# Will this change to a Trainium2 kernel pass its check?

The kernel runs 3 model parts in a row (dcn, ernie, nllbd) on the 8 cores of one Trainium2 chip. It is written with Tile and Bass and kept as a source tree under src/, which a build step joins into one file. The check builds it, runs it in the instruction-level simulator with the race detector on, and compares the outputs with a reference. The source before the change passes.

## The change

~~~diff
--- a/src/dcn/plan.py
+++ b/src/dcn/plan.py
@@ -32,9 +32,9 @@
     ("dcn.small", (128, 3, c.ROWS), F32, "dcn.d3", "dcn.d3"),
     ("dcn.yo", BLOCK, BF16, "dcn.d3", "late.mlp"),
     ("dcn.yp", (128, c.KT, 2 * c.NEXT), BF16, "dcn.load", "ernie.qkv"),
-    ("dcn.out0", (c.LEAD, c.HALF), BF16, "late.attn", "late.attn"),
-    ("dcn.out1", (c.NEXT, c.HALF), BF16, "late.attn", "late.attn"),
-    ("dcn.out2", (c.NEXT, c.HALF), BF16, "late.attn", "late.attn"),
+    ("dcn.out0", (c.LEAD, c.HALF), BF16, "late.attn", "late.mlp"),
+    ("dcn.out1", (c.NEXT, c.HALF), BF16, "late.attn", "late.mlp"),
+    ("dcn.out2", (c.NEXT, c.HALF), BF16, "late.attn", "late.mlp"),
 ]
 SHARED = ["dcn.x1p", "dcn.x2p", "dcn.h1p", "dcn.h2p", "dcn.stat.p", "dcn.yp"]
 def loads(ins, core):
--- a/src/schedule.py
+++ b/src/schedule.py
@@ -1,5 +1,4 @@
 from contextlib import ExitStack
-from itertools import islice
 from concourse import mybir
 from src.common import consts, norms, warm
 from src.common.arena import Arena
@@ -78,8 +77,8 @@
         steps(rest)
         store(k, 1, k.done2, k.y1, slice(192, 768))
         k.exchange.finish()
-FILL = {"mo": 3, "x1": 2, "pp": 3, "over": 4, "norm a": 2, "m0": 2, "y0": 2, "norm c": 1, "softmax 1": 1}
-FILL |= {"m1": 3, "y1": 2, "norm m": 1, "hid": 3, "y2": 1}
+FILL = {"mo": 3, "x1": 2, "pp": 3, "over": 4, "norm a": 2, "softmax 0": 2, "m0": 3, "y0": 2}
+FILL |= {"norm c": 1, "softmax 1": 1, "m1": 2, "y1": 1, "norm m": 1, "hid": 2, "y2": 1}
 def steps(work, n=None):
     for _ in work if n is None else range(n):
         if n is not None:
@@ -118,13 +117,11 @@
 def other_work(k, part):
     yield from attention.Attention(k, part, [0, 1], [2], [3]).steps()
     yield from oproj.run(k, part, [0, 1])
+    yield from dcn_out.send(k, [0, 1])
     norms.load_tables(k)
     oproj.peer(k, part, 2)
     yield
-    hidden = mlp.up(k, part, [(2, 3), (0, 1)])
-    yield from islice(hidden, 3)
-    yield from dcn_out.send(k, [0, 1])
-    yield from hidden
+    yield from mlp.up(k, part, [(2, 3), (0, 1)])
     yield from mlp.down(k, part, [[0, 1, 2, 3]] * 2)
     ernie_out.turn(k, part, [0, 1])
     k.done2 = ernie_out.send(k, part)
~~~

## Review

The change moves dcn_out.send ahead of mlp.up, alters FILL, and extends three dcn.out tiles to late.mlp. Which steps does src/schedule.py run?

~~~text
$ cat -n src/schedule.py | sed -n '1,80p'
1	from contextlib import ExitStack
2	from itertools import islice
3	from concourse import mybir
4	from src.common import consts, norms, warm
5	from src.common.arena import Arena
6	from src.common.exchange import Exchange
7	from src.common.kernel import Kernel
8	from src.common.pipeline import Pipes
9	from src.common.spmd import Core
10	from src.common.stream import CALM, SLOT, Stream
11	from src.dcn import config as dcn_config
12	from src.dcn import cross, deep, load, norm
13	from src.dcn import out as dcn_out
14	from src.dcn import plan as dcn_plan
15	from src.ernie import attention, mlp, oproj, qkv
16	from src.ernie import config as ernie_config
17	from src.ernie import out as ernie_out
18	from src.ernie import plan as ernie_plan
19	from src.ernie import tables as ernie_tables
20	from src.nllbd import config as nllbd_config
21	from src.nllbd import inputs, layer, memory
22	from src.nllbd import plan as nllbd_plan
23	from src.nllbd import tables as nllbd_tables
24	BF16 = mybir.dt.bfloat16
25	ET = mybir.EngineType
26	STAGES = [
27	    *("dcn.load", "dcn.c0", "dcn.d1", "dcn.c1", "dcn.d2", "dcn.d3", "ernie.qkv"),
28	    *("early.attn", "early.mlp", "nllbd.mem", "nllbd.run", "late.attn", "late.mlp"),
29	]
30	BESIDE = {
31	    "late.attn": {"early.attn", "early.mlp", "nllbd.mem", "nllbd.run"},
32	    "late.mlp": {"early.mlp", "nllbd.mem", "nllbd.run"},
33	}
34	RING = 27
35	def buffers():
36	    ring = [("ring", (128, RING * SLOT // 2), BF16, STAGES[0], STAGES[-1])]
37	    fixed = [(n, s, d, STAGES[0], STAGES[-1]) for n, s, d in consts.BUFFERS]
38	    return ring + fixed + dcn_plan.BUFFERS + ernie_plan.BUFFERS + nllbd_plan.BUFFERS
39	def shards():
40	    return dcn_config.shards() | ernie_config.shards() | nllbd_config.shards()
41	def run(tc, ins, outs):
42	    nc = tc.nc
43	    k = Kernel(tc, ins, outs)
44	    with ExitStack() as stack:
45	        k.arena = Arena(tc, STAGES, buffers(), BESIDE)
46	        k.arena.open(stack)
47	        k.y0 = nc.dram_tensor("y0_rank0", [1024, 1024], BF16)
48	        k.y1 = nc.dram_tensor("y1_rank0", [768, 1024], BF16)
49	        landing = dcn_plan.SHARED + ernie_plan.SHARED + nllbd_plan.SHARED
50	        for name in landing:
51	            k.new(name)
52	        shared = [k[n][:] for n in landing] + [k.y0[:, :], k.y1[:, :]]
53	        me, other = Core(nc.sync), Core(nc.scalar)
54	        load.vectors(k, nc.scalar)
55	        load.fetch(k, load.tiles(k), me, nc.sync)
56	        k.pipes = Pipes(tc)
57	        k.stream = Stream(tc, k.arena.sbuf_pool, k.arena.where["ring"], RING, nc.sync)
58	        dcn = dcn_plan.loads(ins, me)
59	        k.stream.follow(dcn[:4])
60	        k.stream.depth = CALM
61	        k.stream.follow(dcn[4:])
62	        consts.build(k)
63	        k.exchange = stack.enter_context(Exchange(tc, sems=48, shared=shared))
64	        norms.load_tables(k)
65	        stages(k, me, other)
66	def stages(k, me, other):
67	    with k.tc.manual_schedule(engines={ET.PE, ET.Activation, ET.DVE, ET.Pool, ET.SP}):
68	        first_layer(k, me, other)
69	        early, late = ernie_config.EARLY, ernie_config.LATE
70	        qkv.own(k)
71	        steps(k.memory)
72	        k.stream.release("nllbd.memory")
73	        qkv.peer(k)
74	        rest = other_work(k, late)
75	        fill = lambda gap: steps(rest, FILL.get(gap, 0))
76	        front(k, early, fill)
77	        layer.run(k, [4, 5, 6, 7], fill, lambda: stored_early(k))
78	        steps(rest)
79	        store(k, 1, k.done2, k.y1, slice(192, 768))
80	        k.exchange.finish()
~~~

The FILL gap counts drive steps over one generator, rest, with a final steps(rest) at line 78. What are the remaining lines of src/schedule.py, including the old FILL, front and other_work?

~~~text
$ cat -n src/schedule.py | sed -n '80,150p'
80	        k.exchange.finish()
81	FILL = {"mo": 3, "x1": 2, "pp": 3, "over": 4, "norm a": 2, "m0": 2, "y0": 2, "norm c": 1, "softmax 1": 1}
82	FILL |= {"m1": 3, "y1": 2, "norm m": 1, "hid": 3, "y2": 1}
83	def steps(work, n=None):
84	    for _ in work if n is None else range(n):
85	        if n is not None:
86	            next(work, None)
87	def first_layer(k, me, other):
88	    warm.spin(k, 7, 36)
89	    load.turn(k)
90	    ernie_tables.fetch(k, other, k.nc.scalar)
91	    k.dcn_vec.cast()
92	    k.dcn_vec.add("d3", "n", dcn_config.KT)
93	    cross.layer(k, 0, [0, 1])
94	    deep.first(k, 0, [2, 3])
95	    cross.layer(k, 1, [0, 1])
96	    deep.first(k, 1, [4, 5])
97	    nllbd_tables.fetch(k, k.nc.scalar)
98	    memory.fetch(k, k.nc.sync)
99	    ernie, nllbd = ernie_plan.loads(k.ins, me), nllbd_plan.loads(k.ins, me)
100	    k.stream.follow(nllbd[:1] + ernie + nllbd[1:])
101	    cross.layer(k, 2, [0, 1])
102	    deep.second(k, 0, 2, 2, send=2)
103	    norm.center(k, 6)
104	    deep.second(k, 2, 1, 3)
105	    norm.variance(k, 7)
106	    deep.second(k, 3, 1, 2, send=2)
107	    last = deep.Third(k, [0, 1, 4, 5])
108	    last.own()
109	    k.nllbd_vec.cast()
110	    nllbd_tables.mask(k)
111	    k.memory = memory.run(k, [2, 3])
112	    steps(k.memory, 8)
113	    ernie_tables.build(k, 6)
114	    norm.finish(k)
115	    last.peer()
116	    warm.spin(k, 7, 40)
117	    norm.output(k, last.acc)
118	def other_work(k, part):
119	    yield from attention.Attention(k, part, [0, 1], [2], [3]).steps()
120	    yield from oproj.run(k, part, [0, 1])
121	    norms.load_tables(k)
122	    oproj.peer(k, part, 2)
123	    yield
124	    hidden = mlp.up(k, part, [(2, 3), (0, 1)])
125	    yield from islice(hidden, 3)
126	    yield from dcn_out.send(k, [0, 1])
127	    yield from hidden
128	    yield from mlp.down(k, part, [[0, 1, 2, 3]] * 2)
129	    ernie_out.turn(k, part, [0, 1])
130	    k.done2 = ernie_out.send(k, part)
131	    k.stream.release(*("ernie." + n for n in ("o", "gate", "up", "down")))
132	    yield
133	def store(k, i, done, gathered, rows):
134	    body = lambda: k.nc.sync.dma_start(out=k.outs[i][rows, :], in_=gathered[rows, :])
135	    k.exchange.on_rank0([(*done, gathered[:, :])], [ET.SP], body)
136	def stored_early(k):
137	    store(k, 0, k.done0, k.y0, slice(0, 1024))
138	    store(k, 1, k.done1, k.y1, slice(0, 192))
139	def front(k, part, fill):
140	    attn = attention.Attention(k, part, [4, 5], [6], [7]).steps()
141	    steps(attn, 1)
142	    attention.values(k, 0)
143	    steps(attn)
144	    fill("mo")
145	    steps(oproj.run(k, part, [4]))
146	    fill("x1")
147	    oproj.peer(k, part, 5)
148	    steps(mlp.up(k, part, [(6, 7), (4, 5)]))
149	    steps(mlp.down(k, part, [[6], [7]], lambda: fill("pp")))
150	    ernie_out.turn(k, part, [4])
~~~

The diff places dcn_out.send directly after oproj.run of the late part, both with banks [0, 1]. Which tiles, engines and yields does src/dcn/out.py use?

~~~text
$ cat -n src/dcn/out.py | sed -n '1,80p'
1	from concourse import mybir
2	from src.dcn import config as c
3	BF16 = mybir.dt.bfloat16
4	def send(k, banks):
5	    yo, tiles = k["dcn.yo"], []
6	    for i, (n, at, *_) in enumerate(c.row_tiles(0)):
7	        pt = k.arena.bank(banks[i % len(banks)], (128, c.KT, 128), BF16, name="turn")
8	        for m in range(c.KT):
9	            k.nc.tensor.transpose(pt[:n, m, :], yo[:, m, at : at + n], k.ident[:])
10	        t = k.new(f"dcn.out{i}")
11	        k.nc.vector.tensor_copy(t[:].rearrange("n (f m) -> n m f", m=c.KT), pt[:n])
12	        tiles.append(t)
13	        if i < 2:
14	            yield
15	    def pieces(rank):
16	        cols = slice(rank % 2 * c.HALF, (rank % 2 + 1) * c.HALF)
17	        return [
18	            (c.rows_of(k.y0, tile, cols), t[:], share) for t, tile, share in zip(tiles, c.row_tiles(rank // 2), (4, 6, 6))
19	        ]
20	    k.done0 = k.exchange.to_rank0(pieces)
21	    yield
~~~

src/dcn/out.py transposes dcn.yo through banks 0 and 1 and copies with the vector engine. The stage lists at src/schedule.py lines 26 to 33 decide which buffers may overlap. How does src/common/arena.py place the buffers?

~~~text
$ cat -n src/common/arena.py | sed -n '1,80p'
1	from concourse import bass, mybir
2	LIMIT = 207 * 1024
3	BANKS = 8
4	BANK_BYTES = 2048
5	def _size(shape, dtype):
6	    n = mybir.dt.size(dtype)
7	    for d in shape[1:]:
8	        n *= d
9	    return -(-n // 64) * 64
10	class Arena:
11	    def __init__(self, tc, stages, buffers, beside):
12	        self.tc, self.where, self.specs, self.when = tc, {}, {}, {}
13	        place = {name: i for i, name in enumerate(stages)}
14	        for name, shape, dtype, first, last in buffers:
15	            assert name not in self.specs, name
16	            self.specs[name] = (shape, dtype)
17	            used = set(stages[place[first] : place[last] + 1])
18	            self.when[name] = used, used.union(*(beside.get(s, ()) for s in used))
19	        self._place()
20	    def _meet(self, a, b):
21	        (a, near_a), (b, near_b) = self.when[a], self.when[b]
22	        return bool(a & near_b or b & near_a)
23	    def _place(self):
24	        size = {n: _size(*spec) for n, spec in self.specs.items()}
25	        for name in sorted(size, key=lambda n: (-size[n], n)):
26	            at = 0
27	            for lo, hi in sorted((self.where[o], self.where[o] + size[o]) for o in self.where if self._meet(o, name)):
28	                if at + size[name] <= lo:
29	                    break
30	                at = max(at, hi)
31	            self.where[name] = at
32	        self.top = max(self.where[n] + size[n] for n in size)
33	        assert self.top <= LIMIT, f"SBUF plan needs {self.top} bytes per partition: {sorted((-s, n) for n, s in size.items())[:50]}"
34	    def open(self, stack):
35	        self.sbuf_pool = stack.enter_context(self.tc.tile_pool(name="arena", bufs=1))
36	        self.psum_pool = stack.enter_context(self.tc.tile_pool(name="banks", bufs=1, space=bass.MemoryType.PSUM))
37	    def sb(self, name):
38	        shape, dtype = self.specs[name]
39	        return self.sbuf_pool.tile(list(shape), dtype, name=name.replace(".", "_"), offset=self.where[name])
40	    def bank(self, index, shape, dtype=mybir.dt.float32, name="acc"):
41	        assert _size(shape, dtype) <= BANK_BYTES and index < BANKS, (index, shape)
42	        return self.psum_pool.tile(list(shape), dtype, name=name, offset=index * BANK_BYTES)
~~~

arena.py packs tiles by size and stage. Gap names such as m0 and softmax 1 likely come from the nllbd layer. In which order does src/nllbd/layer.py call fill, and which banks does it hold there?

~~~text
$ cat -n src/nllbd/layer.py | sed -n '1,80p'
1	from src.common import warm
2	from src.nllbd import attention, inputs, mlp, proj
3	from src.nllbd import config as c
4	def run(k, banks, fill, halfway):
5	    attention.buffers(k)
6	    x0, x1, x2, out = k["nllbd.take"], k.new("nllbd.x1"), k.new("nllbd.x2"), k.new("nllbd.out")
7	    fill("over")
8	    inputs.norm(k, x0, "a", banks[2:4], fill)
9	    attention.own(k, banks, fill)
10	    fill("m0")
11	    proj.output(k, 0, proj.small(k, "o"), k["nllbd.m0"], "b_o", x0, x1, banks[0], fill)
12	    inputs.norm(k, x1, "c", banks[2:4], fill)
13	    attention.cross(k, banks, fill)
14	    fill("m1")
15	    halfway()
16	    proj.output(k, 1, proj.small(k, "co"), k["nllbd.m1"], "b_co", x1, x2, banks[0], fill)
17	    k.stream.release("nllbd.small")
18	    inputs.norm(k, x2, "m", banks[2:4], fill)
19	    hidden = mlp.up(k, banks[0])
20	    fill("hid")
21	    warm.spin(k, banks[2], 30)
22	    proj.output(k, 2, k.stream.get("nllbd.down")[:].rearrange("p r b n -> p (r b) n"), hidden, "b_down", x2, out, banks[1], fill)
23	    k.stream.release("nllbd.down")
24	    rows = k.outs[2].rearrange("(i j) f -> j i f", j=2)
25	    for j in range(2):
26	        k.nc.sync.dma_start(out=rows[j], in_=out[j * c.PART : (j + 1) * c.PART, :])
~~~

The late stages sit beside early.mlp and the nllbd ones. Which rows and stages does src/ernie/plan.py hold, and which could share bytes with dcn.out?

~~~text
$ cat -n src/ernie/plan.py | sed -n '1,80p'
1	from concourse import mybir
2	from src.common.stream import Load, halves, packed
3	from src.common.spmd import span
4	from src.ernie import config as c
5	F32, BF16 = mybir.dt.float32, mybir.dt.bfloat16
6	BOTH = (128, 2 * c.KT, c.TOK)
7	QKV, ATTN = "ernie.qkv", "late.attn"
8	BUFFERS = [
9	    ("ernie.vec.raw", (128, 16), BF16, "dcn.load", "dcn.d3"),
10	    ("ernie.vec.cols", (128, 16), F32, "dcn.load", "late.mlp"),
11	    ("ernie.tab.n", (c.TILE, 4, c.DIM // 2), BF16, "dcn.load", "dcn.d3"),
12	    ("ernie.tab.d", (c.TILE, 4, c.DIM), BF16, "dcn.load", "dcn.d3"),
13	    ("ernie.tab", (128, 2, c.TOK), BF16, "dcn.load", QKV),
14	    ("ernie.tabr", (128, 2, c.TOK), F32, QKV, QKV),
15	    ("ernie.turn", (128, 128), BF16, "dcn.load", QKV),
16	    ("ernie.tq", (128, 2), F32, "dcn.load", "dcn.d3"),
17	    ("ernie.tk", (128, 4, c.KEYS), F32, "dcn.load", "dcn.d3"),
18	    ("ernie.mask", (128, 2, 4, c.KEYS), BF16, "dcn.load", ATTN),
19	    ("ernie.sq", BOTH, BF16, QKV, QKV),
20	    ("ernie.r", (128, c.TOK), F32, QKV, QKV),
21	    ("ernie.gx", BOTH, BF16, QKV, QKV),
22	    ("ernie.kv", (128, 2, c.TOK), BF16, QKV, "late.mlp"),
23	    ("ernie.qs", (128, 2, 2, c.TOK), BF16, QKV, QKV),
24	    ("ernie.rope", (128, 2, 2, 2, c.TOK), BF16, QKV, QKV),
25	    ("ernie.kvall", (128, 4, 2, c.TOK), BF16, "dcn.load", ATTN),
26	    ("ernie.vt", (128, c.KEY_TILES, 4, c.KEYS), BF16, QKV, QKV),
27	    ("ernie.v", (128, c.KEY_TILES, c.DIM), BF16, QKV, ATTN),
28	    ("ernie.q", (128, c.UNITS, c.HEADS, c.ROWS), BF16, QKV, ATTN),
29	    ("ernie.st", (128, c.UNITS, 2), F32, QKV, ATTN),
30	    ("ernie.tops", (128, c.UNITS, 2, 2), F32, QKV, ATTN),
31	]
32	SHARED = ["ernie.kvall"]
33	def part_buffers(part):
34	    n, tiles, name = part.n, part.units[0] // 2 + 1, part.name
35	    block = (128, c.KT, n)
36	    attn, rest = name + ".attn", name + ".mlp"
37	    own = [
38	        ("p", (128, 3, tiles, 128), BF16, attn, attn),
39	        ("pt", (128, 2, tiles, 128), BF16, attn, attn),
40	        ("mo", (128, c.HEADS, n), BF16, attn, rest),
41	        ("x1", block, F32, rest, rest),
42	        ("x1o", block, BF16, rest, rest),
43	        ("gx", (128, 2 * c.KT, 2, n), BF16, rest, rest),
44	        ("sq", (128, 2 * c.KT, 2, n), BF16, rest, rest),
45	        ("r", (128, 2 * n), F32, rest, rest),
46	        ("act", (128, 2, 3, part.group, 2 * n), BF16, rest, rest),
47	        ("hid", (128, c.MT, 2 * n), BF16, rest, rest),
48	        ("part", (128, 2, 2, c.KT, n), BF16, rest, rest),
49	        ("yo", block, BF16, rest, rest),
50	        *((f"out{i}", (rows, c.HALF), BF16, rest, rest) for i, rows in enumerate(part.tiles)),
51	    ]
52	    landing = [("mp", (128, c.HEADS, n), BF16), ("x1p", (128, 3, c.KT, n), BF16), ("pp", (128, 4, c.KT, n), BF16)]
53	    own += [(s, shape, d, "dcn.load", rest) for s, shape, d in landing]
54	    return [(f"{name}.{s}", *spec) for s, *spec in own]
55	BUFFERS += part_buffers(c.EARLY) + part_buffers(c.LATE)
56	SHARED += [f"{p.name}.{s}" for p in (c.EARLY, c.LATE) for s in ("mp", "x1p", "pp")]
57	def loads(ins, core):
58	    w = {n: ins[f"ernie_w_{n}"] for n in ("q", "k", "v", "o", "gate", "up", "down")}
59	    own_first = list(enumerate(core.halves(c.HALF)))
60	    def rows(n, start):
61	        return packed(w[n][span(start, c.HALF), :], c.KT)
62	    kv = [(lambda t, h=h, i=i: t[:, h, i], rows(n, start)) for h, start in own_first for i, n in enumerate(("k", "v"))]
63	    out = [Load("ernie.kv", (2, 2, c.KT, c.DIM), kv), *halves("ernie.q", core, w["q"], c.HALF)]
64	    heads = [
65	        (lambda t, h=h: t[:, h * c.HEADS : (h + 1) * c.HEADS], w["o"][span(start, 1024), :].rearrange("(k p) n -> p k n", p=128))
66	        for h, start in enumerate(core.halves(1024))
67	    ]
68	    out.append(Load("ernie.o", (2 * c.HEADS, c.HALF), heads))
69	    for n in ("gate", "up"):
70	        parts = [(lambda t, h=h: t[:, h * c.KT : (h + 1) * c.KT], rows(n, start)) for h, start in own_first]
71	        out.append(Load("ernie." + n, (2 * c.KT, c.HIDDEN), parts))
72	    return out + [Load("ernie.down", (c.MT, 1024), [(lambda t: t[:], packed(w["down"], c.MT))])]
~~~

The arena also receives the nllbd rows. Which buffers and stages does src/nllbd/plan.py hold, and which are landing tiles?

~~~text
$ cat -n src/nllbd/plan.py | sed -n '1,80p'
1	from concourse import mybir
2	from src.common.stream import Load, packed
3	from src.nllbd import config as c
4	F32, BF16 = mybir.dt.float32, mybir.dt.bfloat16
5	ALL = (128, c.KT, c.POS)
6	WIDE = (c.POS, 1024)
7	NORMS = ("g_a", "b_a", "g_c", "b_c", "g_m", "b_m")
8	OWN = ("b_q", "b_k", "b_cq", "b_ck", "b_up")
9	BIAS_ROWS = ("b_v", "b_cv", "b_o", "b_co", "b_down")
10	ROWS = 8 * len(NORMS) + 4 + 4
11	SMALL = {"memory": ("ck", "cv"), "small": ("q", "k", "v", "o", "cq", "co")}
12	MEM, RUN = "dcn.d3", "nllbd.run"
13	BUFFERS = [
14	    ("nllbd.vec.raw", (128, ROWS), BF16, "dcn.load", MEM),
15	    ("nllbd.vec.cols", (128, ROWS), F32, "dcn.load", RUN),
16	    ("nllbd.rows", (1, len(BIAS_ROWS), 128), BF16, "dcn.load", RUN),
17	    ("nllbd.tq", (c.POS, 1), F32, "dcn.load", MEM),
18	    ("nllbd.tk", (c.POS, c.POS), F32, "dcn.load", MEM),
19	    ("nllbd.mask", (c.POS, c.POS), BF16, "dcn.load", RUN),
20	    ("nllbd.mem.n", (128, c.MEM_TILES, 1024), BF16, "dcn.c1", MEM),
21	    ("nllbd.mem.t", (128, c.KT, c.MEM), BF16, MEM, "ernie.qkv"),
22	    ("nllbd.ck", (128, c.MEM), BF16, MEM, RUN),
23	    ("nllbd.cv", (128, c.MEM_TILES, c.OWN), BF16, MEM, RUN),
24	    ("nllbd.take", WIDE, BF16, "dcn.load", RUN),
25	    ("nllbd.x1", WIDE, F32, RUN, RUN),
26	    ("nllbd.x2", WIDE, F32, RUN, RUN),
27	    ("nllbd.xn", WIDE, BF16, RUN, RUN),
28	    ("nllbd.bn", (c.POS, 2, 6), F32, RUN, RUN),
29	    ("nllbd.mv", (c.POS, 4), F32, RUN, RUN),
30	    ("nllbd.h", ALL, BF16, RUN, RUN),
31	    ("nllbd.qk", (128, 2, c.POS), BF16, RUN, RUN),
32	    ("nllbd.v", (c.POS, 1, c.OWN), BF16, RUN, RUN),
33	    ("nllbd.p", (c.POS, 2, c.MEM), BF16, RUN, RUN),
34	    ("nllbd.pt", (128, 2, c.MEM_TILES, c.POS), BF16, RUN, RUN),
35	    ("nllbd.st", (c.POS, 4, 2), F32, RUN, RUN),
36	    ("nllbd.tops", (c.POS, 4, 2, 2), F32, RUN, RUN),
37	    ("nllbd.mix", (128, 2, c.POS), BF16, RUN, RUN),
38	    ("nllbd.y", (c.POS, 3, c.OWN), BF16, RUN, RUN),
39	    ("nllbd.hid", (128, 4 * c.POS), BF16, RUN, RUN),
40	    ("nllbd.out", WIDE, BF16, RUN, RUN),
41	]
42	LANDING = [
43	    *((f"nllbd.m{i}", ALL, BF16, "dcn.load", RUN) for i in range(2)),
44	    *((f"nllbd.y{i}", (c.POS, 8, c.OWN), BF16, "dcn.load", RUN) for i in range(3)),
45	    ("nllbd.hall", (128, 8, 4 * c.POS), BF16, "dcn.load", RUN),
46	]
47	BUFFERS += LANDING
48	SHARED = ["nllbd.take", *(name for name, *_ in LANDING)]
49	def loads(ins, core):
50	    w = {n: ins["nllbd_w_" + n] for names in (*SMALL.values(), ("up", "down")) for n in names}
51	    rows = {n: packed(a, c.KT) for n, a in w.items()}
52	    for n in ("o", "co"):
53	        rows[n] = w[n].rearrange("(k p) n -> p k n", p=128)
54	    rows["down"] = w["down"].rearrange("(r p b) n -> p r b n", r=8, b=4)
55	    def several(load):
56	        parts = [(lambda t, i=i: t[:, i], rows[n]) for i, n in enumerate(SMALL[load])]
57	        return Load("nllbd." + load, (len(parts), 8, 128), parts)
58	    up = Load("nllbd.up", (8, c.HIDDEN), [(lambda t: t[:], rows["up"])])
59	    down = Load("nllbd.down", (8, 4, 128), [(lambda t, r=r: t[:, r], rows["down"][:, r]) for r in range(8)])
60	    return [several("memory"), several("small"), up, down]
~~~

Hazards named: (a) bytes shared after new lifetimes or a plan over the limit, (b) done0 read before it exists, (c) banks 0 and 1 reused. The order of oproj.run, the send and oproj.peer changes. Which yields, banks, tiles and exchanges does src/ernie/oproj.py have?

~~~text
$ cat -n src/ernie/oproj.py | sed -n '1,60p'
1	from concourse import mybir
2	from src.common import norms
3	from src.common.matmul import Accumulators, project, strided
4	from src.ernie import config as c
5	ALU = mybir.AluOpType
6	def run(k, part, banks):
7	    nc, name = k.nc, part.name
8	    w = strided(k.stream.get("ernie.o")[:], c.KT)
9	    acc = Accumulators(k, banks, 512 // (c.KT // len(banks)), c.KT, used=part.n)
10	    for half, mixed in enumerate((k[name + ".mo"], k[name + ".mp"])):
11	        for m in range(c.KT):
12	            project(k, acc, [m], [(w, half * c.HEADS, mixed, c.HEADS)], first=half == 0, last=half == 1)
13	            if m == 1 or half == 0 and m == 3:
14	                yield
15	    x, xo = k.new(name + ".x1"), k.new(name + ".x1o")
16	    for m in range(c.KT):
17	        at = slice(64 + part.first, 64 + part.first + part.n)
18	        nc.vector.tensor_tensor(x[:, m, :], acc(m), k["dcn.yo"][:, m, at], op=ALU.add)
19	    nc.vector.tensor_copy(xo[:], x[:])
20	    k.exchange.die(k[name + ".x1p"][:], lambda rank, q: xo[:], (1, 2, 3))
21	    k.new(name + ".gx"), k.new(name + ".sq")
22	    _scaled(k, part, 0, xo[:])
23	    yield
24	def _scaled(k, part, q, x):
25	    half, pair = q % 2, q // 2
26	    gx, sq = (k[f"{part.name}.{n}"][:, half * c.KT : (half + 1) * c.KT, pair, :] for n in ("gx", "sq"))
27	    norms.gain_and_square(k, x, gx, sq, lambda i: k.ernie_vec.col("g_m", half * c.KT + i))
28	def peer(k, part, bank):
29	    name = part.name
30	    for q in (1, 2, 3):
31	        _scaled(k, part, q, k[name + ".x1p"][:, q - 1])
32	    r, sq = k.new(name + ".r"), k[name + ".sq"][:].rearrange("p b a n -> p b (a n)")
33	    ps = norms.column_sums(k, bank, [sq], 2 * part.n)
34	    norms.rstd(k, r[:], ps[:], c.EPS, scale=1.0 / (2 * c.HALF))
~~~

The new FILL adds a gap named softmax 0 and the old one lacks it. Where does src/nllbd/attention.py call fill, and what precedes it?

~~~text
$ cat -n src/nllbd/attention.py | sed -n '1,80p'
1	from concourse import mybir
2	from src.common import softmax
3	from src.nllbd import config as c
4	from src.nllbd import proj
5	F32, BF16 = mybir.dt.float32, mybir.dt.bfloat16
6	def attend(k, q, keys, v, mask, step, banks, fill):
7	    nc = k.nc
8	    n = keys.shape[1]
9	    tiles = -(-n // 128)
10	    rows = n // tiles
11	    p, pt = k["nllbd.p"], k["nllbd.pt"]
12	    for h in range(c.HEADS):
13	        at = slice(h * c.DIM, (h + 1) * c.DIM)
14	        s = k.arena.bank(banks[h], (c.POS, n), F32, name="score")
15	        nc.tensor.matmul(s[:], lhsT=q[at, :], rhs=keys[at, :], start=True, stop=mask is None)
16	        if mask is not None:
17	            nc.tensor.matmul(s[:], lhsT=k.ident[: c.POS, : c.POS], rhs=mask, start=False, stop=True)
18	        softmax.exponents(k, [s[:]], [p[:, h, :n]], *_stats(k, step, h), c.SCALE)
19	    fill(f"softmax {step}")
20	    for h in range(c.HEADS):
21	        softmax.normalize(k, [p[:, h, :n]], *_stats(k, step, h))
22	    mixed = k.arena.bank(banks[0], (128, c.POS), F32, name="mix")
23	    for h in range(c.HEADS):
24	        turned = k.arena.bank(banks[2 + h], (rows, tiles, c.POS), BF16, name="turn")
25	        for t in range(tiles):
26	            nc.tensor.transpose(turned[:, t, :], p[:, h, t * rows : (t + 1) * rows], k.ident[: c.POS, : c.POS])
27	        (nc.scalar.copy if h else nc.vector.tensor_copy)(pt[:rows, h, :tiles], turned[:])
28	        for t in range(tiles):
29	            nc.tensor.matmul(
30	                mixed[h * c.DIM : (h + 1) * c.DIM, :], lhsT=v(h, t), rhs=pt[:rows, h, t, :], start=t == 0, stop=t == tiles - 1
31	            )
32	    out = k["nllbd.mix"][:, step, :]
33	    nc.vector.tensor_copy(out, mixed[:])
34	    k.exchange.gather_all(k[f"nllbd.m{step}"][:], out)
35	def _stats(k, step, h):
36	    return k["nllbd.st"][:, 2 * step + h], k["nllbd.tops"][:, 2 * step + h]
37	def buffers(k):
38	    for n in ("p", "pt", "st", "tops", "mix", "qk", "y"):
39	        k.new("nllbd." + n)
40	def own(k, banks, fill):
41	    h, qk, v = k["nllbd.h"], k["nllbd.qk"], k.new("nllbd.v")
42	    proj.heads(k, proj.small(k, "q"), h, "b_q", qk[:, 0, :], banks[0])
43	    proj.heads(k, proj.small(k, "k"), h, "b_k", qk[:, 1, :], banks[1])
44	    proj.rows(k, proj.small(k, "v"), h, 1, "b_v", v[:], banks[2])
45	    part = lambda h, t: v[:, t, h * c.DIM : (h + 1) * c.DIM]
46	    attend(k, qk[:, 0, :], qk[:, 1, :], part, k["nllbd.mask"][:], 0, banks, fill)
47	def cross(k, banks, fill):
48	    qk, cv = k["nllbd.qk"], k["nllbd.cv"]
49	    proj.heads(k, proj.small(k, "cq"), k["nllbd.h"], "b_cq", qk[:, 0, :], banks[2])
50	    part = lambda h, t: cv[:, t, h * c.DIM : (h + 1) * c.DIM]
51	    attend(k, qk[:, 0, :], k["nllbd.ck"][:], part, None, 1, banks, fill)
~~~

Late attention supplies the first steps of the filler. How many yields does src/ernie/attention.py have, and which tiles and banks does each step take?

~~~text
$ cat -n src/ernie/attention.py | sed -n '1,80p'
1	from concourse import mybir
2	from src.common import softmax
3	from src.ernie import config as c
4	F32, BF16 = mybir.dt.float32, mybir.dt.bfloat16
5	def values(k, bank):
6	    pt = k.arena.bank(bank, (128, c.KEY_TILES, c.DIM), BF16, name="turn")
7	    vt = k.new("ernie.vt")
8	    k.nc.scalar.copy(vt[:], k["ernie.kvall"][:, :, 1, :].rearrange("p j (t n) -> p t j n", n=c.KEYS))
9	    for t in range(c.KEY_TILES):
10	        k.nc.tensor.transpose(pt[:, t, :], vt[:, t].rearrange("p j n -> p (j n)"), k.ident[:])
11	    k.nc.vector.tensor_copy(k.new("ernie.v")[:], pt[:])
12	class Attention:
13	    def __init__(self, k, part, scores, turned, mixed):
14	        self.k, self.part = k, part
15	        self.banks = scores, turned, mixed
16	        if part is c.EARLY:
17	            k.new("ernie.st"), k.new("ernie.tops")
18	        self.p, self.pt, self.mo = (k.new(f"{part.name}.{n}") for n in ("p", "pt", "mo"))
19	    def steps(self):
20	        units = list(enumerate(self.part.units))
21	        flight = []
22	        for unit in units + [None, None]:
23	            flight.append((*unit, self.exponents(*unit, self.scores(*unit))) if unit else None)
24	            oldest, middle, _ = ([None, None] + flight)[-3:]
25	            out = self.product(*oldest[:2]) if oldest else None
26	            if middle:
27	                self.flip(*middle)
28	            if oldest:
29	                self.keep(oldest[1], out)
30	            yield
31	        self.k.exchange.swap([(self.k[f"{self.part.name}.mp"][:], self.mo[:])])
32	        yield
33	    def scores(self, turn, s):
34	        k, nc, tiles = self.k, self.k.nc, s // 2 + 1
35	        keys = k["ernie.kvall"][:, :, 0, :].rearrange("p j (t n) -> p t j n", n=c.KEYS)
36	        rows = k["ernie.q"][:, s].rearrange("p h n -> p (h n)")
37	        banks, out = self.banks[0], []
38	        for first in range(0, tiles, 4):
39	            n = min(4, tiles - first)
40	            at = banks[(first // 4 if tiles > 4 else turn) % len(banks)]
41	            ps = k.arena.bank(at, (128, 4, 4, c.KEYS), F32, name="score")
42	            last = first + n == tiles
43	            nc.tensor.matmul(ps[:, :n], lhsT=rows, rhs=keys[:, first : first + n], start=True, stop=not last)
44	            if last:
45	                nc.tensor.matmul(ps[:, n - 1], lhsT=k.ident[:], rhs=k["ernie.mask"][:, s % 2], start=False, stop=True)
46	            out.append(ps[:, :n].rearrange("p t j n -> p (t j n)"))
47	        return out
48	    def exponents(self, turn, s, ps):
49	        p = self.p[:, turn % 3]
50	        out = [p[:, 4 * i : 4 * i + x.shape[1] // 128].rearrange("p t n -> p (t n)") for i, x in enumerate(ps)]
51	        softmax.exponents(self.k, ps, out, self.k["ernie.st"][:, s], self.k["ernie.tops"][:, s], c.SCALE)
52	        return out
53	    def flip(self, turn, s, p):
54	        k, turned, tiles = self.k, self.banks[1], s // 2 + 1
55	        softmax.normalize(k, p, k["ernie.st"][:, s], k["ernie.tops"][:, s])
56	        pt = k.arena.bank(turned[turn % len(turned)], (128, c.KEY_TILES, 128), BF16, name="turn")
57	        for t in range(tiles):
58	            k.nc.tensor.transpose(pt[:, t, :], self.p[:, turn % 3, t, :], k.ident[:])
59	        k.nc.scalar.copy(self.pt[:, turn % 2, :tiles], pt[:, :tiles])
60	    def product(self, turn, s):
61	        k, mixed, tiles = self.k, self.banks[2], s // 2 + 1
62	        out = k.arena.bank(mixed[turn % len(mixed)], (128, 128), F32, name="mix")
63	        for t in range(tiles):
64	            w = self.pt[:, turn % 2, t, :]
65	            k.nc.tensor.matmul(out[:], lhsT=k["ernie.v"][:, t, :], rhs=w, start=t == 0, stop=t == tiles - 1)
66	        return out
67	    def keep(self, s, out):
68	        at = s * c.ROWS - self.part.first
69	        mo = self.mo[:, :, at : at + c.ROWS]
70	        self.k.nc.vector.tensor_copy(mo, out[:].rearrange("p (h n) -> p h n", n=c.ROWS))
~~~

Sizes in the plans depend on constants of the config files. Which values does src/ernie/config.py set?

~~~text
$ grep -rnE '^[A-Z_, ]+ = |^class|^    (n|name|units|group|tiles)|Part\(' src
src/ernie/config.py:2:STRIDE = 4
src/ernie/config.py:3:TOK = 192
src/ernie/config.py:4:TILE = 96
src/ernie/config.py:5:HALF = 512
src/ernie/config.py:6:KT = HALF // 128
src/ernie/config.py:7:HEADS = 8
src/ernie/config.py:8:DIM = 128
src/ernie/config.py:9:ROWS = 16
src/ernie/config.py:10:UNITS = TOK // ROWS
src/ernie/config.py:11:KEYS = 32
src/ernie/config.py:12:KEY_TILES = TOK // KEYS
src/ernie/config.py:13:HIDDEN = 768
src/ernie/config.py:14:MT = HIDDEN // 128
src/ernie/config.py:15:SCALE = 0.088388348
src/ernie/config.py:16:EPS = 1e-6
src/ernie/config.py:17:NEG = -(2.0**30)
src/ernie/config.py:19:class Part:
src/ernie/config.py:20:    name: str
src/ernie/config.py:22:    n: int
src/ernie/config.py:23:    group: int
src/ernie/config.py:24:    tiles: tuple
src/ernie/config.py:31:EARLY = Part("early", 0, 48, 3, (48,))
src/ernie/config.py:32:LATE = Part("late", 48, 144, 1, (72, 72))
src/ernie/tables.py:8:ALU = mybir.AluOpType
src/ernie/tables.py:10:    n, tq = k.new("ernie.tab.n"), k.new("ernie.tq")
src/ernie/tables.py:25:    nc = k.nc
src/ernie/tables.py:29:    nc.vector.tensor_copy(dup[:].rearrange("p a (f o) -> p (a f) o", o=2), pairs)
src/ernie/tables.py:33:    nc.scalar.copy(tab[:].rearrange("p a (t n) -> p (a t) n", t=2), pt[:])
src/ernie/tables.py:36:    nc.gpsimd.iota(tk[:], pattern=[[1, 4], [c.STRIDE, c.KEYS]], base=0, channel_multiplier=0, allow_small_or_imprecise_dtypes=True)
src/ernie/tables.py:40:    nc, r = k.nc, k.new("ernie.turn")
src/ernie/tables.py:42:    nc.gpsimd.memset(r[:], 0.0)
src/ernie/mlp.py:6:ALU = mybir.AluOpType
src/ernie/mlp.py:7:ACT = mybir.ActivationFunctionType
src/ernie/mlp.py:9:    name, n, width = part.name, part.group, 2 * part.n
src/ernie/mlp.py:34:    nc, name, n = k.nc, part.name, part.n
src/ernie/mlp.py:52:    nc.vector.tensor_tensor(pp[:, 0:2], pp[:, 0:2], pp[:, 2:4], op=ALU.add)
src/ernie/mlp.py:53:    nc.vector.tensor_tensor(x[:], x[:], pp[:, 1], op=ALU.add)
src/ernie/mlp.py:54:    nc.vector.tensor_tensor(out[:], x[:], pp[:, 0], op=ALU.add)
src/ernie/plan.py:6:BOTH = (128, 2 * c.KT, c.TOK)
src/ernie/plan.py:7:QKV, ATTN = "ernie.qkv", "late.attn"
(202 lines in all)
~~~

The steps are counted from yields: attention 12, oproj 4, send 3. Which constants give the sizes of dcn tiles?

~~~text
$ grep -rnE '=|return|def ' src/dcn/config.py
2:ROWS = 256
3:LEAD = 64
4:NEXT = 96
5:STRIDE = 4
6:HALF = 512
7:KT = HALF // 128
8:EPS = 1e-5
9:def shards():
10:    cols = (None, "hbm")
11:    out = {f"dcn_w_{n}": cols for n in ("c0", "c1", "c2", "d1", "d2", "d3")}
12:    out |= {f"dcn_b_{n}": ("hbm",) for n in ("c0", "c1", "c2", "d1", "d2", "d3", "n")}
13:    out["dcn_g_n"] = ("hbm",)
14:    return out
15:def row_tiles(pair):
19:def rows_of(view, tile, cols):
20:    n, _, first, step, at = tile
21:    if step == 1:
22:        return view[span(first, n), cols]
23:    return view.rearrange("(n s) f -> n s f", s=step)[first // step : first // step + n, span(at, 1), cols].rearrange(
~~~

Does the changed kernel pass the check?

## Verdict

1. The change sends dcn.out right after the late oproj.run (src/schedule.py 118-127) and extends dcn.out0-2 to late.mlp. Steps up to the end of the send are 12+4+3.
2. Bytes: under arena.py 20-31, worked by hand, dcn.out0 had offset 23040 beyond the ring, inside late.sq. It now lies at 85120, behind late.yo, and the three tiles end at 88192. late.out0 and late.out1 follow. The smaller tiles come after them and likely stay below 211968-110592=101376. early.pt moves to 23040, over late.sq, which is allocated later. Closed.
3. done0: the send ends at step 19 in gap m0 (3+2+3+4+2+2+3), before halfway at layer.py 15. Closed.
4. Banks: the softmax 0 gap (nllbd/attention.py 19) holds banks 4-7 tiles at most; the filler uses banks 0-3.

Forecast: passes.

## The check

~~~text
tile_stack_dcn_ernie_nllbd.py: 39 modules, 1482 lines
Relative error of output 0 in the simulator: 4.282e-03
Relative error of output 1 in the simulator: 5.280e-03
Relative error of output 2 in the simulator: 6.239e-03
1 passed
~~~

## What the pass rests on

The run passed. The weightiest choice is likely the dcn.out lifetime: with late.attn the plan puts dcn.out0 at 23040, inside late.sq, which peer still reads. How does k.new in src/common/kernel.py open tiles?

~~~text
$ cat -n src/common/kernel.py | sed -n '1,40p'
1	class Kernel:
2	    def __init__(self, tc, ins, outs):
3	        self.tc, self.nc, self.ins, self.outs = tc, tc.nc, ins, outs
4	        self.arena = self.stream = self.exchange = self.pipes = None
5	        self.live = {}
6	    def new(self, name):
7	        tile = self.live[name] = self.arena.sb(name)
8	        return tile
9	    def __getitem__(self, name):
10	        return self.live[name]
~~~

With a fixed offset, the outcome depends on when Tile frees an overlapped tile. Which lines of lib/concourse/tile_rust.pyi speak of overlap, offset or release?

~~~text
$ grep -rnE 'overlap|offset=|[Rr]elease|tile slot' lib/concourse/tile_rust.pyi
(library or docs, not printed)
~~~

k.new places a tile at its planned offset and keeps it in self.live. lib/concourse/tile_rust.pyi line 729 was pointed to for the making of releases. Does it put a release after the last access in the program, even past a later overlapping tile?

~~~text
$ cat -n lib/concourse/tile_rust.pyi | sed -n '715,750p'
(library or docs, not printed)
~~~

The remaining question is what a later read of an overlapped tile meets. Which docs pages describe tile release and a wait for a slot?

~~~text
$ grep -rnE '[Ss]lot.*(release|wait)|release.*(last|access|slot)|deadlock' docs
(library or docs, not printed)
~~~

docs/trainium-docs/programming-models/02-tile.md line 48 was pointed to: tiles with offsets may overlap and Tile adds waits. What follows if an overlapped tile is read afterwards?

~~~text
$ cat -n docs/trainium-docs/programming-models/02-tile.md | sed -n '46,51p'
(library or docs, not printed)
~~~

The page says that a tile's first write waits for the last use of tiles written earlier on its bytes. With the three rows back at late.attn, dcn.out0 lies inside late.sq by hand calculation. Does the vector copy of dcn.out0 then wait on a reader that stands behind it?

The stage late.mlp on dcn.out0-2 keeps them off late.sq. oproj.run writes late.sq in part before the send, and oproj.peer fills the rest and sums it on the tensor engine after the send. With late.attn alone the plan puts dcn.out0 at 23040 beyond the ring, where late.sq starts. The vector copy into dcn.out0 then waits for the last use of late.sq, but the vector writes that this use needs stand behind that copy in the manual order, so a cycle should arise at the build.

~~~diff
--- a/src/dcn/plan.py
+++ b/src/dcn/plan.py
@@ -32,9 +32,9 @@
     ("dcn.small", (128, 3, c.ROWS), F32, "dcn.d3", "dcn.d3"),
     ("dcn.yo", BLOCK, BF16, "dcn.d3", "late.mlp"),
     ("dcn.yp", (128, c.KT, 2 * c.NEXT), BF16, "dcn.load", "ernie.qkv"),
-    ("dcn.out0", (c.LEAD, c.HALF), BF16, "late.attn", "late.mlp"),
-    ("dcn.out1", (c.NEXT, c.HALF), BF16, "late.attn", "late.mlp"),
-    ("dcn.out2", (c.NEXT, c.HALF), BF16, "late.attn", "late.mlp"),
+    ("dcn.out0", (c.LEAD, c.HALF), BF16, "late.attn", "late.attn"),
+    ("dcn.out1", (c.NEXT, c.HALF), BF16, "late.attn", "late.attn"),
+    ("dcn.out2", (c.NEXT, c.HALF), BF16, "late.attn", "late.attn"),
 ]
 SHARED = ["dcn.x1p", "dcn.x2p", "dcn.h1p", "dcn.h2p", "dcn.stat.p", "dcn.yp"]
 def loads(ins, core):
~~~

Likely a deadlock at the build: Tile's scheduler should report instructions or tile slots waiting on each other, with the vector copy into dcn_out0 waiting for the release of late_sq; the 8 cores should never run.

~~~text
tile_stack_dcn_ernie_nllbd.py: 39 modules, 1482 lines
E   concourse.bass_interp.DeadlockException: Deadlock detected!
E   Tile dcn_out0_4147 (needed by I-4148, InstTensorCopy from src/dcn/out.py:11) is waiting for a slot of tag 'offset=133632 bytes=1024 bufs=1 align_bytes=32' of pool 'arena' (bufs=1); live tiles on the bytes of that tag's free slots: late_sq_4120.
E   Tile turn_4156 (needed by I-4157, InstMatmult from src/dcn/out.py:9) is waiting for a slot of tag 'offset=0 bytes=2048 bufs=1 align_bytes=32' of pool 'banks' (bufs=1); all of that tag's slots are held by turn_4142.
E   If the tiles on a line above must be live at the same time, raise bufs= for their tag or give some of them another tag.
E   If tiles on the same bytes must be live at the same time, give one of them other bytes, for example with offset= or a larger ring window.
Core 0 deadlocked waiting for tile slot dcn_out0_4147 (space=SB, bytes=131072, tag=Some("offset=133632 bytes=1024 bufs=1 align_bytes=32_arena_95")) in I-4148
Core 0 deadlocked waiting for tile slot turn_4156 (space=PSUM, bytes=262144, tag=Some("offset=0 bytes=2048 bufs=1 align_bytes=32_banks_98")) in I-4157
(cores stuck: [0]; every core's waits and its program are in check.log)
1 failed
~~~

## Why

With dcn.out0-2 kept to late.mlp in src/dcn/plan.py, src/common/arena.py gives them bytes apart from late.sq, and the change passes. The send now stands between oproj.run, which writes a part of late.sq, and oproj.peer, which writes the rest and sums it. With the three rows back at late.attn the build deadlocked: the copy into dcn_out0 waited for bytes on which late_sq was live, while the remaining writes and the sum of late.sq stood behind that copy. That run isolates the three lifetimes together, not the new FILL. In these sources, dcn.out0 on bytes of late.sq held while its copy came after oproj.peer and failed once the copy came before it, where separate bytes held.

Read before the verdict: src/schedule.py:1-80, src/schedule.py:80-150, src/dcn/out.py:1-80, src/common/arena.py:1-80, src/nllbd/layer.py:1-80, src/ernie/plan.py:1-80, src/nllbd/plan.py:1-80, src/ernie/oproj.py:1-60, src/nllbd/attention.py:1-80, src/ernie/attention.py:1-80.
